# Will this change to a Trainium2 kernel pass its check?

The kernel runs 3 model parts in a row (fastc, vitl, phimoe) on the 8 cores of one Trainium2 chip. It is written with Tile and Bass and kept as a source tree under src/, which a build step joins into one file. The check builds it, runs it in the instruction-level simulator with the race detector on, and compares the outputs with a reference. The source before the change passes.

## The change

~~~diff
--- a/src/fastc/conv.py
+++ b/src/fastc/conv.py
@@ -62,10 +62,10 @@
         keep_warm(m, 7)
         for g in range(GROUPS):
             turner.flip(xn_block(g), 4, xn[g])
+            keep_warm(m, 2 if g else 4, 4)
             hT = turner.scaled(f.hT[:, g, :, :], 4, lambda k: f.cols("g_c", k), lambda k: f.cols("b_c", k), alone=g == 0)
             made = gates = gated(m, f, g, hT)
-        tanh = act.now()
-        done.at(tanh, f.gate)
+        done.at(act.now(), f.gate, m.arena.pairs[0])
         keep_warm(m, 2)
         pe.wait(made, zero)
         conved = []
@@ -80,15 +80,16 @@
         keep_warm(m, 4)
         def turned_dw(g):
             turner.flip(xn_block(g), 4, xn[g])
+            keep_warm(m, 2, 3)
             return turner.scaled(f.hT[:, g, :, :], 4, lambda k: f.cols("g_dw", k), lambda k: f.cols("b_dw", k), ACT.Silu)
         done.at(pe.now(), f.u)
-        done.at(gates, f.gate, f.u)
+        done.at(gates, f.gate, f.u, m.arena.pairs[1])
         pe.wait(xn[1])
         project(m, f, done, "b_pw2", f.pw2, turned_dw, range(4))
         done.at(pe.now(), f.hT)
         stay_warm(m, 7)
         done.pe = [f.mix_got, m.const.ident, m.const.pick, f.rows, f.late.rows, f.pw1, f.diag, f.pw2, *m.arena.pairs[0:3]]
-        done.act = [f.late.cols, m.arena.pairs[0]]
-        done.dve = [f.x, *s.own(), *s.xn, f.late.cols, f.mask, m.arena.pairs[1]]
+        done.act = [f.late.cols]
+        done.dve = [f.x, *s.own(), *s.xn, f.late.cols, f.mask]
         done.pool = [s.rstd, s.mv, m.const.half, f.u]
 
--- a/src/fastc/ffn.py
+++ b/src/fastc/ffn.py
@@ -2,7 +2,7 @@
 from src.common.engines import Banks, section
 from src.common.names import ACT, ALU
 from src.common.norms import Turner, in_turn
-from src.common.warm import stay_warm
+from src.common.warm import keep_warm
 from src.fastc.config import GROUPS, HIDDEN, ROWS
 TILES = 6
 def add_bias(m, out, rows, r, n):
@@ -33,6 +33,7 @@
         for g in range(GROUPS):
             turner.flip(lambda k: s.xn[g][0:ROWS, 128 * k : 128 * k + 128], 4)
             done.at(pe.now(), s.xn[g])
+            keep_warm(m, 2 if g else 5, 3)
             hT = turner.scaled(f.hT[:, g, :, :], 4, lambda k: f.cols("g_" + tag, k), lambda k: f.cols("b_" + tag, k), alone=g == 0)
             if g == 0:
                 meanwhile.emit()
--- a/src/fastc/qkv.py
+++ b/src/fastc/qkv.py
@@ -3,6 +3,7 @@
 from src.common.exchange import swap
 from src.common.names import ACT, ALU
 from src.common.norms import Turner, in_turn
+from src.common.warm import keep_warm
 from src.fastc.config import GROUPS, HALO, OWN, OWN_ROWS, ROWS
 from src.fastc.ffn import add_bias
 HALF = OWN // 2
@@ -36,12 +37,13 @@
             sent[g, i] = dve.did(nc.vector.tensor_tensor(out, by_head(f.straight[:, i, :]), by_head(f.turned[:, i, :]), ALU.add))
         for g in range(GROUPS):
             turner.flip(lambda k: s.xn[g][0:ROWS, 128 * k : 128 * k + 128], 4)
+            keep_warm(m, 2 if g else 5, 3)
             hT = turner.scaled(f.hT[:, g, :, :], 4, lambda k: f.cols("g_a", k), lambda k: f.cols("b_a", k), alone=g == 0)
             project(g, 0, hT)
             project(g, 1, hT)
             rotate(g, 0)
             rotate(g, 1)
-        done.pe = [*s.xn, f.late.rows, m.const.ident, f.hT, f.wqk, f.rot, f.raw, *m.arena.pairs[0:2]]
+        done.pe = [*s.xn, f.late.rows, m.const.ident, m.const.pick, f.hT, f.wqk, f.rot, f.raw, *m.arena.pairs[0:2]]
         done.act = [f.raw, f.late.cols, m.arena.pairs[0]]
         done.dve = [f.late.cols, f.trigT, f.raw, f.straight, f.turned, f.qk, m.arena.pairs[1]]
 def values(m, f):
~~~

## Review

The change adds keep_warm runs between turner.flip and turner.scaled in conv.py, ffn.py and qkv.py, and moves the releases of arena pairs 0 and 1. The first question is what src/fastc/conv.py orders today around gated, done.at and the pairs.

~~~text
$ cat -n src/fastc/conv.py | sed -n '1,80p'
1	from src.common.consts import add_row
2	from src.common.engines import section
3	from src.common.names import ACT, ALU
4	from src.common.norms import Turner, in_turn
5	from src.common.warm import keep_warm, stay_warm
6	from src.fastc.config import EPS, GROUPS, HALO, ROWS, TAPS, WINDOW
7	from src.fastc.ffn import add_bias
8	def project(m, f, done, key, w, hT, order):
9	    nc, pe, dve, made = m.nc, m.pe, m.dve, []
10	    for g in range(GROUPS):
11	        add_row(m, m.arena.bank(4 + g)[0:ROWS, :], *f.row(key), ROWS)
12	    for g in range(GROUPS):
13	        ps, ticks = m.arena.bank(4 + g)[0:ROWS, :], hT(g)
14	        for n, k in enumerate(order):
15	            pe.wait(ticks[k])
16	            last = nc.tensor.matmul(ps, lhsT=f.hT[:, g, k, :], rhs=w[:, k, :], start=False, stop=n == 3)
17	        made.append(pe.did(last))
18	    def add(g):
19	        dve.wait(made[g])
20	        t = dve.did(nc.vector.tensor_tensor(f.x[:, g, :], m.arena.bank(4 + g)[0:ROWS, :], f.x[:, g, :], ALU.add))
21	        if key == "b_pw2":
22	            done.at(t, m.arena.pairs[2])
23	        return f.x[:, g, :], t
24	    out = f.norm.norm_both(m, [lambda: add(0), lambda: add(1)], EPS)
25	    for g in range(GROUPS if key == "b_pw2" else 0):
26	        done.at(out[g], f.norm.xn[g])
27	    return out
28	def gated(m, f, g, hT):
29	    nc, pe, act, dve = m.nc, m.pe, m.act, m.dve
30	    (rows, at), first = f.row("b_pw1"), f.late.at["b_pw1"]
31	    for bank, half in ((g, 1), (2 + g, 0)):
32	        for t in range(4):
33	            ps, c = m.arena.bank(bank)[:, t * ROWS : (t + 1) * ROWS], 512 * half + 128 * t
34	            for n, k in enumerate(in_turn(4, g == 0)):
35	                pe.wait(hT[k])
36	                nc.tensor.matmul(ps, lhsT=f.pw1[:, k, c : c + 128], rhs=f.hT[:, g, k, :], start=n == 0, stop=False)
37	            last = add_bias(m, ps, f.late.rows, first + 4 * half + t, ROWS)
38	        ready = pe.did(last)
39	        src = m.arena.bank(bank)[:, 0 : 4 * ROWS].rearrange("p (k t) -> p k t", t=ROWS)
40	        if half:
41	            act.wait(ready)
42	            gate = act.did(nc.scalar.activation(out=f.gate[:, g, :, :], in_=src, func=ACT.Tanh, scale=0.5))
43	        else:
44	            dve.wait(ready, gate)
45	            c = HALO + g * ROWS
46	            made = dve.did(nc.vector.scalar_tensor_tensor(f.u[:, :, c : c + ROWS], f.gate[:, g, :, :], 1.0, src, ALU.add, ALU.mult))
47	    dve.wait(made)
48	    c = WINDOW if g else HALO
49	    return dve.did(nc.vector.tensor_scalar(f.u[:, :, c : c + HALO], f.u[:, :, c : c + HALO], f.mask[:, g : g + 1], None, ALU.mult))
50	def conv(m, f):
51	    nc, pe, act, dve, pool, s = m.nc, m.pe, m.act, m.dve, m.pool, f.norm
52	    xn_block = lambda g: lambda k: s.xn[g][0:ROWS, 128 * k : 128 * k + 128]
53	    with section(m, "conv") as done:
54	        turner = Turner(m, done, f.hT, ROWS)
55	        for c in (slice(0, HALO), slice(HALO + WINDOW, 224)):
56	            zero = pool.did(nc.gpsimd.memset(f.u[:, :, c], 0.0))
57	        def turned_mix(g):
58	            turner.flip(lambda k: f.mix_got[:, g, 128 * k : 128 * k + 128], 4)
59	            return turner.plain(f.hT[:, g, :, :], 4)
60	        xn = project(m, f, done, "b_o", f.wo, turned_mix, in_turn(4))
61	        done.at(pe.now(), f.wo)
62	        keep_warm(m, 7)
63	        for g in range(GROUPS):
64	            turner.flip(xn_block(g), 4, xn[g])
65	            hT = turner.scaled(f.hT[:, g, :, :], 4, lambda k: f.cols("g_c", k), lambda k: f.cols("b_c", k), alone=g == 0)
66	            made = gates = gated(m, f, g, hT)
67	        tanh = act.now()
68	        done.at(tanh, f.gate)
69	        keep_warm(m, 2)
70	        pe.wait(made, zero)
71	        conved = []
72	        for g in range(GROUPS):
73	            for t in range(4):
74	                ps = m.arena.bank(4 + g)[:, t * 128 : t * 128 + 128]
75	                for j in range(TAPS):
76	                    c = g * ROWS + j
77	                    last = nc.tensor.matmul(ps, lhsT=f.u[:, t, c : c + 128], rhs=f.diag[:, t, j, :], start=j == 0, stop=j == TAPS - 1)
78	            conved.append((m.arena.bank(4 + g)[0:ROWS, :], pe.did(last)))
79	        xn = s.norm_both(m, [lambda: conved[0], lambda: conved[1]], EPS)
80	        keep_warm(m, 4)
~~~

Separately from conv.py, the new runs depend on keep_warm, imported from src.common.warm. What bank, width and tensors does keep_warm touch, and what does its bank argument select?

~~~text
$ cat -n src/common/warm.py | sed -n '1,30p'
1	def idle_matmul(m, out):
2	    pick = m.const.pick[:, :, :].rearrange("p j c -> p (j c)")
3	    return m.nc.tensor.matmul(out, lhsT=m.const.ident[:, :], rhs=pick[:, 0:512], start=True, stop=True)
4	def stay_warm(m, n, free=None):
5	    m.pe.wait(free)
6	    keep_warm(m, n - 1)
7	    m.pe.did(idle_matmul(m, m.arena.bank(0)))
8	def keep_warm(m, n, bank=0):
9	    for _ in range(n):
10	        idle_matmul(m, m.arena.bank(bank))
~~~

warm.py lines 1 to 10 show that each run writes one whole arena bank with start and stop set, reads ident and pick, and increments nothing. Which file defines Turner, arena, bank and section?

~~~text
$ grep -rnE 'class |def (bank|section|flip|scaled|plain|in_turn|add_row|norm_both|own|swap)' src
src/vitl/state.py:8:class Vitl:
src/vitl/fold.py:3:class Fold:
src/common/arena.py:4:class Arena:
src/common/arena.py:16:    def bank(self, i):
src/common/arena.py:18:    def bank16(self, i):
src/common/engines.py:2:class Line:
src/common/engines.py:19:class Done:
src/common/engines.py:26:def section(m, name):
src/common/engines.py:42:class Banks:
src/common/stream.py:9:class Stream:
src/common/machine.py:7:class Machine:
src/common/consts.py:3:class Consts:
src/common/consts.py:23:def add_row(m, out, rows, j, n, first=True, last=False):
src/common/columns.py:2:class Columns:
src/common/attention.py:4:class Attention:
src/common/exchange.py:5:class Opened:
src/common/exchange.py:26:def swap(out, src, pattern, **sizes):
src/common/norms.py:2:class Norm:
src/common/norms.py:31:    def norm_both(self, m, made, eps):
src/common/norms.py:39:    def own(self):
src/common/norms.py:41:def in_turn(tiles, alone=False):
src/common/norms.py:44:class Turner:
src/common/norms.py:47:    def flip(self, src, tiles, xn=None):
src/common/norms.py:59:    def plain(self, out, tiles, cols=None):
src/common/norms.py:68:    def scaled(self, out, tiles, gain, bias, func=ACT.Identity, alone=False):
src/phimoe/state.py:6:class Phimoe:
src/build.py:43:class Module:
src/build.py:112:            self.edit(n.lineno, line.index(n.name.encode(), line.index(b"class " if isinstance(n, ast.ClassDef) else b"def ", n.col_offset) + 4), n.name, self.prefix + n.name)
src/fastc/start.py:63:class Meanwhile:
src/fastc/state.py:8:class Fastc:
~~~

The grep placed Turner in src/common/norms.py from line 44, Arena in src/common/arena.py and section in src/common/engines.py. Which banks do flip and scaled use, and which ticks does the norm wait for?

~~~text
$ cat -n src/common/norms.py | sed -n '1,80p'
1	from src.common.names import ACT, ALU, BF16, F32
2	class Norm:
3	    def __init__(self, m, name, rows, groups, width, offset, first=0):
4	        self.rows, self.groups, self.width, self.p = rows, groups, width, slice(first, first + rows)
5	        self.parts = max(1, width // 512)
6	        at = m.arena.at
7	        self.stats = at(name + "_stats", [128, groups, self.parts, 6], F32, offset)
8	        offset += (groups * self.parts * 24 + 31) // 32 * 32
9	        self.mv = at(name + "_mv", [128, groups, 2], F32, offset)
10	        self.rstd = at(name + "_rstd", [128, groups], F32, offset + 32)
11	        self.xn = [at(f"{name}_xn{g}", [128, width], BF16, offset + 64 + 2 * width * g) for g in range(groups)]
12	    def clear(self, m):
13	        return m.pool.did(m.nc.gpsimd.memset(self.mv[:, :, :], 1.0))
14	    def part(self, m, g, c, x, ready):
15	        m.dve.wait(ready)
16	        self.last = m.dve.did(m.nc.vector.bn_stats(out=self.stats[self.p, g, c, :], in_=x))
17	    def measure(self, m, g, eps):
18	        nc, dve, pool, p = m.nc, m.dve, m.pool, self.p
19	        dve.wait(self.last)
20	        dve.wait(dve.did(nc.vector.bn_aggr(out=self.mv[p, g, :], in_=self.stats[p, g, :, :])))
21	        pool.wait(dve.did(nc.vector.tensor_scalar(self.mv[p, g, 1:2], self.mv[p, g, 1:2], eps, None, ALU.add)))
22	        return pool.did(nc.gpsimd.tensor_tensor(self.rstd[:, g : g + 1], self.mv[:, g, 1:2], m.const.half[:, 0:1], ALU.pow))
23	    def rows_of(self, g):
24	        return self.mv[self.p, g, 0:1], self.rstd[self.p, g : g + 1]
25	    def apply(self, m, g, x, eps, root=None):
26	        m.dve.wait(root or self.measure(m, g, eps))
27	        return m.dve.did(m.nc.vector.tensor_scalar(self.xn[g][self.p, :], x, *self.rows_of(g), ALU.subtract, ALU.mult))
28	    def norm(self, m, g, x, eps, ready):
29	        self.part(m, g, 0, x, ready)
30	        return self.apply(m, g, x, eps)
31	    def norm_both(self, m, made, eps):
32	        x0, t = made[0]()
33	        self.part(m, 0, 0, x0, t)
34	        root = self.measure(m, 0, eps)
35	        x1, t1 = made[1]()
36	        first = self.apply(m, 0, x0, eps, root)
37	        self.part(m, 1, 0, x1, t1)
38	        return [first, self.apply(m, 1, x1, eps)]
39	    def own(self):
40	        return [self.stats, self.mv, self.rstd]
41	def in_turn(tiles, alone=False):
42	    half = tiles // 2
43	    return list(range(tiles)) if alone else [k for j in range(half) for k in (half + j, j)]
44	class Turner:
45	    def __init__(self, m, done, home, rows, p=None):
46	        self.m, self.done, self.home, self.rows, self.p, self.free = m, done, home, rows, p or slice(0, rows), [None, None]
47	    def flip(self, src, tiles, xn=None):
48	        m, half, ticks = self.m, tiles // 2, []
49	        for i in range(2):
50	            m.pe.wait(xn, self.free[i])
51	            for j in range(half):
52	                to = m.arena.bank16(6 + i)[:, j * self.rows : (j + 1) * self.rows]
53	                t = m.nc.tensor.transpose(to, src(i * half + j), m.const.ident[self.p, self.p])
54	            ticks.append(m.pe.did(t))
55	        self.flipped = ticks
56	        return ticks
57	    def _bank(self, i, half):
58	        return self.m.arena.bank16(6 + i)[:, 0 : half * self.rows].rearrange("p (k t) -> p k t", t=self.rows)
59	    def plain(self, out, tiles, cols=None):
60	        m, half, ticks, cols = self.m, tiles // 2, [], cols or slice(0, self.rows)
61	        for i, line in enumerate((m.act, m.dve)):
62	            line.wait(self.flipped[i])
63	            src, dst = self._bank(i, half)[:, :, cols], out[:, i * half : (i + 1) * half, :]
64	            self.free[i] = line.did(m.nc.scalar.copy(out=dst, in_=src) if i == 0 else m.nc.vector.tensor_copy(out=dst, in_=src))
65	            ticks += [self.free[i]] * half
66	            self.done.at(self.free[i], m.arena.pairs[3], self.home)
67	        return ticks
68	    def scaled(self, out, tiles, gain, bias, func=ACT.Identity, alone=False):
69	        m, half, ticks = self.m, tiles // 2, []
70	        for i in range(2):
71	            by_act = i == 0 or alone or func != ACT.Identity
72	            line = m.act if by_act else m.dve
73	            line.wait(self.flipped[i])
74	            for j in range(half):
75	                k, src = i * half + j, self._bank(i, half)[:, j, :]
76	                if by_act:
77	                    t = m.nc.scalar.activation(out=out[:, k, :], in_=src, func=func, scale=gain(k), bias=bias(k))
78	                else:
79	                    t = m.nc.vector.tensor_scalar(out[:, k, :], src, gain(k), bias(k), ALU.mult, ALU.add)
80	                ticks.append(line.did(t))
~~~

Alongside norms.py, the section bookkeeping decides whether a release is ordered. What do Line.did, Line.wait, Line.now, Done.at and section in src/common/engines.py emit?

~~~text
$ cat -n src/common/engines.py | sed -n '1,70p'
1	from contextlib import contextmanager
2	class Line:
3	    def __init__(self, sem, engine):
4	        self.engine, self.sem, self.n, self.seen = engine, sem, 0, {}
5	    def did(self, ins):
6	        ins.then_inc(self.sem, 1)
7	        self.n += 1
8	        return self, self.n
9	    def wait(self, *ticks):
10	        for tick in ticks:
11	            if tick is None:
12	                continue
13	            line, n = tick
14	            if self.seen.get(line, 0) < n:
15	                self.engine.wait_ge(line.sem, n)
16	                self.seen[line] = n
17	    def now(self):
18	        return self, self.n
19	class Done:
20	    def __init__(self):
21	        self.pe, self.act, self.dve, self.pool, self.more = [], [], [], [], {}
22	    def at(self, tick, *tensors):
23	        line, n = tick
24	        self.more.setdefault((line.sem, n), []).extend(tensors)
25	@contextmanager
26	def section(m, name):
27	    lines = {"pe": m.pe, "act": m.act, "dve": m.dve, "pool": m.pool}
28	    for line in lines.values():
29	        line.n, line.seen = 0, {}
30	    done, table = Done(), {}
31	    with m.tc.tile_critical(name=name, done=table):
32	        yield done
33	        for key, line in lines.items():
34	            tensors = getattr(done, key)
35	            assert line.n > 0 or not tensors, (name, key)
36	            if line.n:
37	                table.setdefault((line.sem, line.n), []).extend(whole(t) for t in tensors)
38	        for key, tensors in done.more.items():
39	            table.setdefault(key, []).extend(whole(t) for t in tensors)
40	def whole(t):
41	    return t[(slice(None),) * len(t.shape)]
42	class Banks:
43	    def __init__(self, m, banks):
44	        self.m, self.banks, self.turn, self.free = m, banks, 0, {}
45	    def take(self):
46	        b = self.banks[self.turn % len(self.banks)]
47	        self.turn += 1
48	        self.m.pe.wait(self.free.get(b))
49	        return b
50	    def give(self, b, tick):
51	        self.free[b] = tick
~~~

The next question is about memory: how does src/common/arena.py map bank numbers to pairs, and which tiles stand behind pairs 0 to 3?

~~~text
$ cat -n src/common/arena.py | sed -n '1,50p'
1	from src.common.names import BF16, F32
2	SLAB_BYTES = 212_000
3	BANK = 512
4	class Arena:
5	    def __init__(self, nc):
6	        self.nc = nc
7	        self.base = (nc.sbuf_base + 31) // 32 * 32
8	        self.slab = nc.alloc_sbuf_tensor("slab", [128, SLAB_BYTES // 4], F32)
9	        self.pairs = [nc.alloc_psum_tensor(f"banks{2 * i}{2 * i + 1}", [128, 2, BANK], F32) for i in range(4)]
10	    def at(self, name, shape, dtype, offset):
11	        size = 4 if dtype == F32 else 2
12	        for n in shape[1:]:
13	            size *= n
14	        assert offset % 32 == 0 and offset + size <= SLAB_BYTES, (name, offset, size)
15	        return self.nc.alloc_sbuf_tensor_at(name, shape, dtype, offset=self.base + offset)
16	    def bank(self, i):
17	        return self.pairs[i // 2][:, i % 2, :]
18	    def bank16(self, i):
19	        return self.bank(i).bitcast(BF16)
~~~

norms.py line 50 makes the PE wait for xn and the turner frees, engines.py line 37 releases done.pe at the last PE tick, and arena.py line 17 puts banks 2 and 3 in pair 1. In src/fastc/ffn.py, who writes and reads bank 3 around the new runs, and what does done.pe list?

~~~text
$ cat -n src/fastc/ffn.py | sed -n '1,80p'
1	from src.common.consts import add_row
2	from src.common.engines import Banks, section
3	from src.common.names import ACT, ALU
4	from src.common.norms import Turner, in_turn
5	from src.common.warm import stay_warm
6	from src.fastc.config import GROUPS, HIDDEN, ROWS
7	TILES = 6
8	def add_bias(m, out, rows, r, n):
9	    return m.nc.tensor.matmul(out, lhsT=rows[:, :], rhs=m.const.ident[:, r : r + 1].to_broadcast([128, n]), start=False, stop=True)
10	def up_group(m, f, g, up, columns, key, hT, banks):
11	    nc, pe, act, ticks = m.nc, m.pe, m.act, []
12	    for first in range(0, 16, TILES):
13	        b, n = banks.take(), min(TILES, 16 - first)
14	        for t in range(first, first + n):
15	            ps = m.arena.bank(b)[:, (t - first) * ROWS : (t - first + 1) * ROWS]
16	            for i, k in enumerate(in_turn(4, g == 0)):
17	                pe.wait(hT[k])
18	                nc.tensor.matmul(ps, lhsT=up[:, k, t * 128 : (t + 1) * 128], rhs=f.hT[:, g, k, :], start=i == 0, stop=False)
19	            last = add_bias(m, ps, columns.rows, columns.at[key] + t, ROWS)
20	        act.wait(pe.did(last))
21	        src, out = m.arena.bank(b)[:, 0 : n * ROWS], f.hid[:, g, first : first + n, :].rearrange("p k t -> p (k t)")
22	        t = act.did(nc.scalar.activation(out=out, in_=src, func=ACT.Silu))
23	        banks.give(b, t)
24	        ticks += [t] * n
25	    return ticks
26	def ffn(m, f, x, tag, up, down, meanwhile, tail, now=(0, 1)):
27	    nc, pe, act, s = m.nc, m.pe, m.act, f.norm
28	    rows, columns = 16 // len(down), f.early if tag == "f1" else f.late
29	    row, at = f.row("b_" + tag + "down")
30	    with section(m, "ffn_" + tag) as done:
31	        meanwhile.before()
32	        turner, banks, hid = Turner(m, done, f.hT, ROWS), Banks(m, (0, 1, 2, 3)), []
33	        for g in range(GROUPS):
34	            turner.flip(lambda k: s.xn[g][0:ROWS, 128 * k : 128 * k + 128], 4)
35	            done.at(pe.now(), s.xn[g])
36	            hT = turner.scaled(f.hT[:, g, :, :], 4, lambda k: f.cols("g_" + tag, k), lambda k: f.cols("b_" + tag, k), alone=g == 0)
37	            if g == 0:
38	                meanwhile.emit()
39	            hid.append(up_group(m, f, g, up, columns, f"b_{tag}up", hT, banks))
40	        meanwhile.later(hid[1][0])
41	        done.at(pe.now(), f.hT, m.arena.pairs[0], m.arena.pairs[1])
42	        done.at(act.now(), m.arena.pairs[0], m.arena.pairs[1])
43	        for g in range(GROUPS):
44	            ps = m.arena.bank(4 + g)[0:ROWS, :]
45	            add_row(m, ps, row, at, ROWS)
46	            for k in range(16):
47	                pe.wait(hid[g][k])
48	                last = nc.tensor.matmul(ps, lhsT=f.hid[:, g, k, :], rhs=down[k // rows][:, k % rows, :], start=False, stop=k == 15)
49	            made = pe.did(last)
50	            if g in now:
51	                join(m, f, done, x, g, made, tail)
52	        meanwhile.end()
53	        done.pe += [up, *down, f.rows, columns.rows, m.const.ident, m.const.pick, f.hid, m.arena.pairs[2]]
54	        done.act += [columns.cols, f.hid]
55	        done.dve += [f.x, *s.own(), columns.cols]
56	        done.pool += [s.rstd, s.mv, m.const.half]
57	        meanwhile.last(done)
58	def join(m, f, done, x, g, made, tail):
59	    m.dve.wait(made)
60	    t = m.dve.did(m.nc.vector.scalar_tensor_tensor(f.x[:, g, :], m.arena.bank(4 + g)[0:ROWS, :], 0.5, x[:, g, :], ALU.mult, ALU.add))
61	    done.at(t, m.arena.pairs[2], x.tensor if hasattr(x, "tensor") else x)
62	    tail(done, g, t)
63	def then_norm(m, f, eps):
64	    def tail(done, g, tick):
65	        done.at(f.norm.norm(m, g, f.x[:, g, :], eps, tick), f.norm.xn[g])
66	    return tail
~~~

In src/fastc/qkv.py, which banks do project and rotate write, who reads them, and is bank 3 still being read when the new run for g equal to 1 is issued?

~~~text
$ cat -n src/fastc/qkv.py | sed -n '1,75p'
1	from src.common.consts import add_row
2	from src.common.engines import section
3	from src.common.exchange import swap
4	from src.common.names import ACT, ALU
5	from src.common.norms import Turner, in_turn
6	from src.fastc.config import GROUPS, HALO, OWN, OWN_ROWS, ROWS
7	from src.fastc.ffn import add_bias
8	HALF = OWN // 2
9	def queries_keys(m, f):
10	    nc, pe, act, dve, s = m.nc, m.pe, m.act, m.dve, f.norm
11	    first = f.late.n - 8
12	    with section(m, "queries_keys") as done:
13	        turner, raw_in, rot_in, sent = Turner(m, done, f.hT, ROWS), {}, {}, {}
14	        def project(g, i, hT):
15	            pe.wait(raw_in.get((g - 1, i)))
16	            for a in range(4):
17	                ps = m.arena.bank(i)[:, a * HALF : (a + 1) * HALF]
18	                for n, k in enumerate(in_turn(4, g == 0)):
19	                    pe.wait(hT[k])
20	                    nc.tensor.matmul(ps, lhsT=f.wqk[:, k, 4 * i + a, :, :].rearrange("p c e -> p (c e)"), rhs=f.hT[:, g, k, OWN_ROWS[g]], start=n == 0, stop=False)
21	                last = add_bias(m, ps, f.late.rows, first + 4 * i + a, HALF)
22	            act.wait(pe.did(last), rot_in.get((g - 1, i)))
23	            raw_in[g, i] = act.did(nc.scalar.copy(out=f.raw[:, i, :], in_=m.arena.bank(i)[:, 0 : 4 * HALF]))
24	        def rotate(g, i):
25	            ps, heads = m.arena.bank(2 + i)[:, 0 : 4 * HALF], [128, 4, HALF]
26	            pe.wait(raw_in[g, i], rot_in.get((g - 1, i)))
27	            turned = pe.did(nc.tensor.matmul(ps, lhsT=f.rot[:, :], rhs=f.raw[:, i, :], start=True, stop=True))
28	            cos, sin = (f.trigT[:, c, HALF * g : HALF * g + HALF].unsqueeze(1).to_broadcast(heads) for c in range(2))
29	            by_head = lambda t: t.rearrange("p (a t) -> p a t", a=4)
30	            dve.wait(raw_in[g, i])
31	            straight = dve.did(nc.vector.tensor_tensor(by_head(f.straight[:, i, :]), by_head(f.raw[:, i, :]), cos, ALU.mult))
32	            dve.wait(turned)
33	            rot_in[g, i] = dve.did(nc.vector.tensor_tensor(by_head(f.turned[:, i, :]), by_head(ps), sin, ALU.mult))
34	            dve.wait(straight, rot_in[g, i])
35	            out = f.qk[:, 4 * i : 4 * i + 4, HALF * g : HALF * g + HALF]
36	            sent[g, i] = dve.did(nc.vector.tensor_tensor(out, by_head(f.straight[:, i, :]), by_head(f.turned[:, i, :]), ALU.add))
37	        for g in range(GROUPS):
38	            turner.flip(lambda k: s.xn[g][0:ROWS, 128 * k : 128 * k + 128], 4)
39	            hT = turner.scaled(f.hT[:, g, :, :], 4, lambda k: f.cols("g_a", k), lambda k: f.cols("b_a", k), alone=g == 0)
40	            project(g, 0, hT)
41	            project(g, 1, hT)
42	            rotate(g, 0)
43	            rotate(g, 1)
44	        done.pe = [*s.xn, f.late.rows, m.const.ident, f.hT, f.wqk, f.rot, f.raw, *m.arena.pairs[0:2]]
45	        done.act = [f.raw, f.late.cols, m.arena.pairs[0]]
46	        done.dve = [f.late.cols, f.trigT, f.raw, f.straight, f.turned, f.qk, m.arena.pairs[1]]
47	def values(m, f):
48	    nc, pe, act = m.nc, m.pe, m.act
49	    with section(m, "values") as done:
50	        for g in range(GROUPS):
51	            ps = m.arena.bank(4 + g)[0:HALF, :]
52	            add_row(m, ps, *f.row("b_v"), HALF)
53	            for k in range(4):
54	                last = nc.tensor.matmul(ps, lhsT=f.hT[:, g, k, OWN_ROWS[g]], rhs=f.wv[:, k, :], start=False, stop=k == 3)
55	            act.wait(pe.did(last))
56	            act.did(nc.scalar.copy(out=f.v[g][:, :, :].rearrange("p s c -> p (s c)"), in_=ps))
57	        act.did(nc.scalar.activation(out=f.rinv[:, 1:2], in_=m.const.half[0:84, 0:1], func=ACT.Exp))
58	        done.pe = [m.const.pick, f.rows, f.hT, f.wv, m.arena.pairs[2]]
59	        done.act = [*f.v, f.rinv, m.const.half, m.arena.pairs[2]]
60	def to_heads(f):
61	    return (swap(f.qT[0:64, HALO : HALO + 1280].rearrange("p (r t) -> p r t", t=OWN), f.qk[0:64, :, :], "R p S t -> S p R t"),
62	            swap(f.kT[0:64, :].rearrange("p (r t) -> p r t", t=OWN), f.qk[64:128, :, :], "R p S t -> S p R t"))
63	def values_to_heads(f):
64	    return (swap(f.V[0:HALF, 0:8, 0:64], f.v[0][:, :, :], "R p S c -> S p R c"),
65	            swap(f.V[HALF:128, 0:8, 0:64], f.v[1][0:48, :, :], "R p S c -> S p R c"),
66	            swap(f.V[:, 8:10, 0:64], f.v[1][48:HALF, :, :], "R (j p) S c -> S (R p) j c", p=16))
~~~

Lines 38 to 43 of qkv.py open one hazard: rotate(0, 1) has the DVE read bank 3 at line 33, and the run for g equal to 1 writes bank 3. The others are ffn bank 3 against Banks and Meanwhile, conv banks 3 and 4, and the moved pair releases. norms.py was shown only to line 80. What does scaled record in done.at and self.free after line 80?

~~~text
$ cat -n src/common/norms.py | sed -n '78,100p'
78	                else:
79	                    t = m.nc.vector.tensor_scalar(out[:, k, :], src, gain(k), bias(k), ALU.mult, ALU.add)
80	                ticks.append(line.did(t))
81	            self.free[i] = ticks[-1]
82	            self.done.at(ticks[-1], m.arena.pairs[3], self.home)
83	        self.done.at(self.flipped[1], m.arena.pairs[3])
84	        return ticks
~~~

The class list put Meanwhile at src/fastc/start.py line 63. For the ffn hazard, do before, emit, later and end write or read bank 3 or add PE waits?

~~~text
$ cat -n src/fastc/start.py | sed -n '40,100p'
40	    nc, pe, act, pool = m.nc, m.pe, m.act, m.pool
41	    with section(m, "zeros") as done:
42	        for t in (f.early.rows[:, :], f.late.rows[:, :], f.rows[:, :, :]):
43	            m.dve.did(nc.vector.memset(t, 0.0))
44	        done.at((m.dve, 1), f.early.rows)
45	        done.dve = [f.rows, f.late.rows]
46	    with section(m, "first_loads") as done:
47	        load_first(m, f, done)
48	        load_rest(m, f, done, stream)
49	    with section(m, "constants") as done:
50	        f.norm.clear(m)
51	        m.const.make(m)
52	        done.pool = [*m.const.all(), f.norm.mv]
53	    with section(m, "first_norm") as done:
54	        keep_warm(m, 11)
55	        pe.did(nc.tensor.matmul(m.arena.bank(0)[:, 0:128], lhsT=m.const.ident[:, :], rhs=m.const.ident[:, :], start=True, stop=True))
56	        act.did(nc.scalar.activation(out=f.rinv[:, 0:1], in_=m.const.half[0:ROWS, 0:1], func=ACT.Silu))
57	        for g, t in enumerate(f.norm.norm_both(m, [lambda g=g: (f.xin[:, g, :], None) for g in range(GROUPS)], EPS)):
58	            done.at(t, f.norm.xn[g])
59	        done.pe = [m.const.ident, m.const.pick, m.arena.pairs[0]]
60	        done.act = [m.const.half, f.rinv]
61	        done.dve = [f.xin, *f.norm.own()]
62	        done.pool = [m.const.half, f.norm.mv, f.norm.rstd]
63	class Meanwhile:
64	    def __init__(self, m, f):
65	        self.m, self.f = m, f
66	    def before(self):
67	        m, f = self.m, self.f
68	        ticks = [c.turn(m, bank, scaled) for c, bank, scaled in ((f.early, 5, ()), (f.taps, 4, (("taps", 0, 36, 0.5),)))]
69	        m.act.wait(ticks[0])
70	        m.dve.wait(ticks[1])
71	    def emit(self):
72	        m, f, nc, dve = self.m, self.f, self.m.nc, self.m.dve
73	        for k in range(4):
74	            for j in range(TAPS):
75	                dve.did(nc.vector.tensor_scalar(f.diag[:, k, j, :], m.const.ident[:, :], f.taps("taps", 4 * j + k), None, ALU.mult))
76	        zero = [dve.did(nc.vector.memset(t, 0.0)) for t in (f.rot[:, :], f.qT[:, :], f.kT[:, :])][-1]
77	        dve.wait(zero)
78	        dve.did(nc.vector.memset(f.kT[64:65, :], 1.0))
79	        dve.did(nc.vector.memset(f.V[:, :, 64:65], 1.0))
80	        for a in (0, 64):
81	            dve.did(nc.vector.tensor_copy(out=f.rot[a : a + 32, a + 32 : a + 64], in_=m.const.ident[a : a + 32, a : a + 32]))
82	            dve.did(nc.vector.tensor_copy(out=f.rot[a + 32 : a + 64, a : a + 32], in_=m.const.minus[a + 32 : a + 64, a + 32 : a + 64]))
83	        self.made = dve.now()
84	    def later(self, tick):
85	        m, f, nc, act = self.m, self.f, self.m.nc, self.m.act
86	        for j in range(2):
87	            for g in range(2):
88	                self.trig = act.did(nc.scalar.copy(out=f.trig[:, j, g, :, :], in_=f.angles[:, j, g, :].unsqueeze(1).to_broadcast([80, 4, 32])))
89	        for c, w in enumerate((f.wq, f.wk)):
90	            act.did(nc.scalar.copy(out=f.wqk[:, :, :, c, :], in_=w[:, :, :].rearrange("p k (h c) -> p k h c", c=64)))
91	    def end(self):
92	        m, f, nc, pe, act = self.m, self.f, self.m.nc, self.m.pe, self.m.act
93	        f.late.turn(m, 0, line=act)
94	        pe.wait(self.trig)
95	        for j in range(2):
96	            ps = m.arena.bank16(1)[:, j * OWN : (j + 1) * OWN]
97	            for g in range(2):
98	                last = nc.tensor.transpose(ps[:, g * 80 : g * 80 + 80], f.trig[:, j, g, :, :].rearrange("p c n -> p (c n)"), m.const.ident[0:80, 0:80])
99	        act.wait(pe.did(last))
100	        act.did(nc.scalar.copy(out=f.trigT[:, :, :].rearrange("p j t -> p (j t)"), in_=m.arena.bank16(1)[:, 0 : 2 * OWN]))
~~~

Also for the ffn hazard, which callers pass a meanwhile object to ffn?

~~~text
$ grep -rnE 'ffn\(|queries_keys\(|conv\(|Meanwhile|tile_critical|detect_race|race' src
src/vitl/enter.py:14:def queries_keys(m, v, part):
src/vitl/enter.py:38:        queries_keys(m, v, 0)
src/vitl/enter.py:46:        queries_keys(m, v, 1)
src/schedule.py:10:from src.fastc.start import Meanwhile, load_small, start
src/schedule.py:25:    ffn(m, f, f.xin, "f1", f.f1up, f.f1down, Meanwhile(m, f), then_norm(m, f, EPS))
src/schedule.py:27:        queries_keys(m, f)
src/schedule.py:39:        conv(m, f)
src/schedule.py:41:        ffn(m, f, f.x, "f2", f.f2up, f.f2down, Fold(m, v), then_out(m, f), now=(0,))
src/common/engines.py:31:    with m.tc.tile_critical(name=name, done=table):
src/fastc/start.py:63:class Meanwhile:
src/fastc/conv.py:50:def conv(m, f):
src/fastc/ffn.py:26:def ffn(m, f, x, tag, up, down, meanwhile, tail, now=(0, 1)):
src/fastc/qkv.py:9:def queries_keys(m, f):
~~~

start.py lines 66 to 100 write banks 5, 4, 0 and 1, not bank 3, and schedule.py line 41 passes Fold to the second ffn. Which banks does src/vitl/fold.py use?

~~~text
$ cat -n src/vitl/fold.py | sed -n '1,60p'
1	from src.common.engines import section
2	from src.common.names import ALU
3	class Fold:
4	    def __init__(self, m, v):
5	        self.m, self.v = m, v
6	    def before(self):
7	        self.cols = self.v.cols.turn(self.m, 5, line=self.m.act)
8	    def emit(self):
9	        m, v, nc, dve, c = self.m, self.v, self.m.nc, self.m.dve, self.v.cols
10	        t = self.cols
11	        for k in range(4):
12	            dve.wait(t)
13	            dve.wait(dve.did(nc.vector.tensor_scalar(v.low[:, :], v.raw[:, k, :], c("g_a", k), None, ALU.mult)))
14	            t = dve.did(nc.vector.scalar_tensor_tensor(v.folded[:, k, :], v.raw[:, 4 + k, :], c("g_a", 4 + k), v.low[:, :], ALU.mult, ALU.add))
15	        a = c.at["b_a"]
16	        dve.did(nc.vector.tensor_copy(out=v.ba16[:, :], in_=c.cols[:, a : a + 8]))
17	    def later(self, tick):
18	        v, nc, dve = self.v, self.m.nc, self.m.dve
19	        zero = [dve.did(nc.vector.memset(t, 0.0)) for t in (v.bv2[:, :], v.b_o[:, :], v.qT[:, :, :], v.kT[:, :, :])][-1]
20	        dve.wait(zero)
21	        dve.did(nc.vector.memset(v.kT[64:65, :, :], 1.0))
22	        dve.did(nc.vector.memset(v.V[:, :, :, 64:65], 1.0))
23	    def end(self):
24	        pass
25	    def last(self, done):
26	        v = self.v
27	        done.pe += [v.cols.rows]
28	        done.act += [v.cols.cols, self.m.arena.pairs[2]]
29	        done.dve += [v.low, v.raw, v.folded, v.cols.cols, v.ba16, v.qT, v.kT, v.V, v.bv2, v.b_o]
30	def fold_bias_now(m, v):
31	    with section(m, "fold_bias") as done:
32	        fold_bias(m, v)
33	        done.pe = [v.raw, v.ba16, v.bv, m.const.pick, m.arena.pairs[1]]
34	        done.dve = [v.bias, v.bv2, v.cols.cols, m.arena.pairs[1]]
35	def fold_bias(m, v):
36	    nc, pe, dve, c = m.nc, m.pe, m.dve, v.cols
37	    ps = m.arena.bank(2)
38	    for j in range(2):
39	        for k in range(8):
40	            t = nc.tensor.matmul(ps[:, j : j + 1], lhsT=v.raw[:, k, 128 * j : 128 * j + 128], rhs=v.ba16[:, k : k + 1], start=k == 0, stop=k == 7)
41	    dve.wait(pe.did(t))
42	    a = c.at["b_q"]
43	    dve.did(nc.vector.tensor_tensor(v.bias[:, :], ps[:, 0:2], c.cols[:, a : a + 2], ALU.add))
44	    ps = m.arena.bank(3)[0:1, 0:128]
45	    for k in range(8):
46	        nc.tensor.matmul(ps, lhsT=v.ba16[:, k : k + 1], rhs=v.raw[:, k, 256:384], start=k == 0, stop=False)
47	    dve.wait(pe.did(nc.tensor.matmul(ps, lhsT=m.const.pick[0:1, 0, 0:1], rhs=v.bv[:, :], start=False, stop=True)))
48	    dve.did(nc.vector.tensor_copy(out=v.bv2[0:1, :], in_=ps))
~~~

fold.py lines 4 to 34 show bank 5 in the ffn section, so ffn bank 3 stays clear. Does the run report bank 3 in queries_keys?

## Verdict

1. The change issues idle matmuls (warm.py 4-10) after flip: bank 4 then bank 3 in conv, bank 3 in ffn and queries_keys. It also releases pairs 0 and 1 earlier for ACT and DVE in conv.
2. conv bank 4: flip waits for xn[g] (norms.py 50), a DVE tick after add(0) reads bank 4 (conv.py 20). Closed. Bank 3 in turned_dw: the PE waited for made (line 70) after the DVE read at line 46. Closed.
3. conv releases: the last tanh reads pair 0 (line 42), the DVE reads pair 1 before gates (46-49), and done.pe keeps both to the last PE tick. Closed.
4. ffn: up_group takes banks 0, 1, 2 for g=0 and 3, 0, 1 for g=1 (ffn.py 12-13, 32), so bank 3 has no pending reader at either run. Meanwhile uses banks 5, 4, 0, 1 and Fold bank 5. done lists pick and pair 1. Closed.
5. queries_keys: rotate(0, 1) writes bank 3 (qkv.py 25-27) and the DVE reads it at line 33. Before, project(1, 0) made the PE wait at line 19 for hT[2], a DVE tick later than rot_in[0, 1], ahead of the next PE write to bank 3. Now the g=1 run writes bank 3 straight after flip, which waits for self.free, both ACT ticks since alone is true for g=0. No DVE tick is waited for.
6. Step 5 weighs most and fires: an unordered PE write against a DVE read.

Forecast: data race.

## The check

~~~text
tile_stack_fastc_vitl_phimoe.py: 35 modules, 1507 lines
E   concourse.bass_interp.WorkerRaceCondition: Worker process crashed during simulation: 1 (exit code 1), 2 (exit code 1), 3 (exit code 1), 4 (exit code 1), 5 (exit code 1), 6 (exit code 1), 7 (exit code 1), 8 (exit code 1)
E   Worker 1 raised bass_rust.PsumBankConflict: PSUM bank conflict (core 0): DVE READ(banks23) and the earlier PE WRITE(banks23) both use PSUM bank 3, partitions 0-31, and nothing orders them: the earlier instruction is PE instruction #285 and engine DVE is only synchronized with PE instructions through #279. Two engines may not access one 2048-byte PSUM bank within the same 32-partition quadrant at the same time, reads included and whether or not their bytes overlap (here partitions 0-127 on PE and 0-127 on DVE): the bank is one single-ported RAM per partition and the hardware does not arbitrate. On trn2 the NEFF runs to completion and NRT reports TRAINIUM_NC_ERROR_TYPE_PSUM_COLLISION (NRT_EXEC_COMPLETED_WITH_ERR, code 1004), a colliding read can return corrupted data and a colliding Activation or DVE write is mostly dropped; measured for every pairing of a PE write, an Activation read or write and a DVE read or write in one block, clean across quadrants and across banks. Order the two with a semaphore wait, or put them on different banks. (neuron-cc's scheduler fences such pairs, i
E   Prior Instruction I-818 :  PE Matmult out=[dt.float32@banks23_set+512:[[1024, 128], [1, 512]]] in=[dt.bfloat16@timed_kernel/pick_96_set:[[672, 128], [1, 512]], dt.bfloat16@timed_kernel/ident_94_set:[[128, 128], [1, 128]]] start_tensor_calc=True stop_tensor_calc=True tile_size=(128, 128) tile_position=(0, 0)  layer=timed_kernel
E   Current Instruction I-809 : DVE TensorTensor wait:S[did_pe]>=23 out=[dt.bfloat16@timed_kernel/fc_turned_128_set+320:[[640, 128], [1, 320]]] in=[dt.float32@banks23_set+512:[[1024, 128], [1, 320]], dt.bfloat16@timed_kernel/fc_trigT_121_set+160:[[320, 128], [0, 4], [1, 80]]] op=AluOpType.mult  update:S[did_dve]++1 layer=timed_kernel
E   Prior WRITE AP: PhysicalAccessPattern(ap=[[1024, 128], [1, 512]], offset=512, dtype=dt.float32, dynamic_ap_info=None, memref='banks23', memsetref='banks23_set', shape_register=None, bass_ap=None)
E   Current READ AP: PhysicalAccessPattern(ap=[[1024, 128], [1, 320]], offset=512, dtype=dt.float32, dynamic_ap_info=None, memref='banks23', memsetref='banks23_set', shape_register=None, bass_ap=None)
E   Prior Instruction Traceback:
E     File "test_sim_stack_fastc_vitl_phimoe.py", line 1161, in test_tile_stack_fastc_vitl_phimoe
E       _rtest()
E     File "test_sim_stack_fastc_vitl_phimoe.py", line 867, in test_tile_stack_fastc_vitl_phimoe
E       _ret = tile_stack_fastc_vitl_phimoe_kernel(tc, ins, outs)
E     File "src/main.py:12, in tile_stack_fastc_vitl_phimoe_kernel
E       schedule__run(common_machine__Machine(tc, ins, outs))
E     File "src/schedule.py:81, in schedule__run
E       schedule__fastc(m, f, v, h, stream)
E     File "src/schedule.py:27, in schedule__fastc
E       fastc_qkv__queries_keys(m, f)
E     File "src/fastc/qkv.py:40, in fastc_qkv__queries_keys
E       common_warm__keep_warm(m, 2 if g else 5, 3)
E     File "src/common/warm.py:10, in common_warm__keep_warm
E       common_warm__idle_matmul(m, m.arena.bank(bank))
E     File "src/common/warm.py:3, in common_warm__idle_matmul
E       return m.nc.tensor.matmul(out, lhsT=m.const.ident[:, :], rhs=pick[:, 0:512], start=True, stop=True)
E   Current Instruction Traceback:
E     File "test_sim_stack_fastc_vitl_phimoe.py", line 1161, in test_tile_stack_fastc_vitl_phimoe
E       _rtest()
E     File "test_sim_stack_fastc_vitl_phimoe.py", line 867, in test_tile_stack_fastc_vitl_phimoe
E       _ret = tile_stack_fastc_vitl_phimoe_kernel(tc, ins, outs)
E     File "src/main.py:12, in tile_stack_fastc_vitl_phimoe_kernel
E       schedule__run(common_machine__Machine(tc, ins, outs))
E     File "src/schedule.py:81, in schedule__run
E       schedule__fastc(m, f, v, h, stream)
E     File "src/schedule.py:27, in schedule__fastc
E       fastc_qkv__queries_keys(m, f)
E     File "src/fastc/qkv.py:45, in fastc_qkv__queries_keys
E       rotate(g, 1)
E     File "src/fastc/qkv.py:34, in rotate
E       rot_in[g, i] = dve.did(nc.vector.tensor_tensor(by_head(f.turned[:, i, :]), by_head(ps), sin, common_names__ALU.mult))
E   (The other workers' errors are in this exception's `raised`, and on stderr.)
1 failed
~~~

## Finding the cause

Yes: the run reports bank 3 in queries_keys, PE matmul I-818 against DVE read I-809. qkv.py lines 23 to 26 of the old numbering show bank 0 read by the ACT under raw_in, which rotate already waits for. Does moving the second run to bank 0 remove the conflict?

PsumBankConflict names bank 3: a PE idle matmul (I-818, qkv.py line 40) precedes an unordered DVE read (I-809, rotate, line 34). For g=0, rotate(0, 1) writes bank 3 and the DVE multiplies from it for rot_in[0, 1]. For g=1, flip waits for the turner frees, which are ACT ticks because alone was true for g=0; the added keep_warm(m, 2 if g else 5, 3) then writes bank 3 without a wait. The next PE wait that covers rot_in[0, 1] comes later, in project(1, 0), for hT[2], a later DVE tick. Bank 0 has no pending reader there: its ACT copy is raw_in[0, 0], for which rotate(0, 0) made the PE wait, and project(1, 0) writes it next. Bank 3 remains right for g=0, before any rotate of the section.

~~~diff
--- a/src/fastc/qkv.py
+++ b/src/fastc/qkv.py
@@ -37,7 +37,7 @@
             sent[g, i] = dve.did(nc.vector.tensor_tensor(out, by_head(f.straight[:, i, :]), by_head(f.turned[:, i, :]), ALU.add))
         for g in range(GROUPS):
             turner.flip(lambda k: s.xn[g][0:ROWS, 128 * k : 128 * k + 128], 4)
-            keep_warm(m, 2 if g else 5, 3)
+            keep_warm(m, 2 if g else 5, 0 if g else 3)
             hT = turner.scaled(f.hT[:, g, :, :], 4, lambda k: f.cols("g_a", k), lambda k: f.cols("b_a", k), alone=g == 0)
             project(g, 0, hT)
             project(g, 1, hT)
~~~

The check likely passes: the g=1 run writes bank 0 after the PE has waited for raw_in[0, 0], done.pe and done.act already list pair 0, and the runs in conv.py and ffn.py meet no pending reader on the lines read.

~~~text
tile_stack_fastc_vitl_phimoe.py: 35 modules, 1507 lines
Relative error of output 0 in the simulator: 3.696e-03
Relative error of output 1 in the simulator: 4.542e-03
Relative error of output 2 in the simulator: 5.443e-03
1 passed
~~~

## Why

In src/fastc/qkv.py, rotate(0, 1) has the PE write bank 3, and the DVE then reads that bank for rot_in[0, 1]. The change's keep_warm for g=1 writes bank 3 after flip, whose self.free ticks for g=0 are both from the ACT; the PE's wait that covers rot_in[0, 1] stands later, in project(1, 0), for hT[2]. The check raised PsumBankConflict between PE matmul I-818 and DVE read I-809, both on bank 3. With only the g=1 run moved to bank 0, where rotate(0, 0) had already made the PE wait for raw_in[0, 0], the check passed, the other added runs unchanged. In queries_keys, the PE's g=1 write to bank 3 failed ahead of any PE wait that covers rot_in[0, 1], and held in the source before and in the version that passed, where such a wait came first.

Read before the verdict: src/fastc/conv.py:1-80, src/common/warm.py:1-30, src/common/norms.py:1-80, src/common/engines.py:1-70, src/common/arena.py:1-50, src/fastc/ffn.py:1-80, src/fastc/qkv.py:1-75, src/common/norms.py:78-100, src/fastc/start.py:40-100, src/vitl/fold.py:1-60.
